# Will this change to a Trainium2 kernel pass its check?

The kernel runs 3 model parts in a row (stable3, qwenmoe, mobilellm) on the 8 cores of one Trainium2 chip. It is written with Tile and Bass and kept as a source tree under src/, which a build step joins into one file. The check builds it, runs it in the instruction-level simulator with the race detector on, and compares the outputs with a reference. The source before the change passes.

## The change

~~~diff
--- a/src/common/consts.py
+++ b/src/common/consts.py
@@ -1,15 +1,15 @@
 import numpy as np
 from concourse import bass
 from concourse.masks import make_identity
-from src.common.base import BF, CORES, F32, P, Buf
+from src.common.base import BF, CORES, F32, P, Bank, Buf
 EPS = 1e-06
 BUFFERS = [
     Buf("c.eye", (P,), BF, "setup", "end"),
     Buf("c.ones", (P,), BF, "setup", "end"),
     Buf("c.who", (4,), F32, "setup", "end"),
     Buf("c.eps", (1,), F32, "setup", "end"),
-    Buf("c.spare", (1,), F32, "setup", "end", 1),
 ]
+BANKS = [Bank("warm", 1, (512,))]
 def who_table():
     table = np.zeros((CORES, P, 4), np.float32)
     table[0::2, :, 0] = 1.0
@@ -22,10 +22,11 @@
     nc.vector.memset(cx.ones[:], 1.0)
     cx.eps = cx.arena.sb("c.eps")
     nc.vector.memset(cx.eps[:], EPS)
-    cx.spare = cx.arena.sb("c.spare")
+def identify(cx):
+    nc = cx.nc
+    cx.pool_id, cx.dve_id = nc.gpsimd.partition_id(), nc.vector.partition_id()
     cx.who = cx.arena.sb("c.who")
     table = nc.inline_tensor(who_table(), name="who_table")
-    cx.pid = nc.scalar.partition_id()
-    nc.scalar.dma_start(out=cx.who[:], in_=table[bass.ds(cx.pid, 1), :, :].rearrange("c p f -> (c p) f"))
+    nc.gpsimd.dma_start(out=cx.who[:], in_=table[bass.ds(cx.pool_id, 1), :, :].rearrange("c p f -> (c p) f"))
     cx.is_even = cx.who[:, 0:1]
 
--- a/src/common/tables.py
+++ b/src/common/tables.py
@@ -1,8 +1,5 @@
-from src.common.base import ACT
-def preload(cx, func):
-    cx.nc.scalar.activation(cx.spare[:], cx.eps[:1], func)
 def silu(cx):
-    preload(cx, ACT.Silu)
+    cx.nc.scalar.preload_act_table_set("silu_and_others")
 def log_exp(cx):
-    preload(cx, ACT.Ln)
+    cx.nc.scalar.preload_act_table_set("natural_log_exp_and_others")
 
--- /dev/null
+++ b/src/common/warm.py
@@ -0,0 +1,5 @@
+def warm(cx, count, columns=128):
+    bank = cx.arena.ps("warm")
+    for _ in range(count):
+        cx.nc.tensor.matmul(bank[:, :columns], cx.eye[:], cx.eye[:, :columns], start=True, stop=True)
+
--- a/src/mobilellm/mlp.py
+++ b/src/mobilellm/mlp.py
@@ -26,7 +26,8 @@
     bank = a.ps("m.down")
     for j in range(J):
         for m in range(M):
-            nc.tensor.matmul(bank[:, j], cx.stream["m.down"][:, m, j::J], cx.m_hid[:, m], start=m == 0, stop=m == M - 1)
+            w = cx.stream["m.down"][:, m, 128 * j : 128 * (j + 1)]
+            nc.tensor.matmul(bank[:, j], w, cx.m_hid[:, m], start=m == 0, stop=m == M - 1)
     cx.stream.retire("m.down")
     cx.m_part = a.sb("m.part")
     nc.vector.tensor_copy(cx.m_part[:], bank[:])
--- a/src/mobilellm/oproj.py
+++ b/src/mobilellm/oproj.py
@@ -6,7 +6,7 @@
     for j in range(J):
         for c in range(6):
             rows = 128 if c < 3 else 64
-            nc.tensor.matmul(bank[:, j], w[:rows, c, j::J], cx.m_mix[:rows, c], start=c == 0, stop=c == 5)
+            nc.tensor.matmul(bank[:, j], w[:rows, c, 128 * j : 128 * (j + 1)], cx.m_mix[:rows, c], start=c == 0, stop=c == 5)
     cx.stream.retire("m.wo")
     cx.x3_part = a.sb("x3.part")
     out = cx.x3_part[:].rearrange("p (j t) -> p j t", t=12)
--- a/src/mobilellm/output.py
+++ b/src/mobilellm/output.py
@@ -6,7 +6,7 @@
     nc = cx.nc
     cx.y2_own = cx.arena.sb("y2.own")
     flat = cx.x3[:].rearrange("p j t -> p (j t)")
-    nc.gpsimd.tensor_copy(cx.y2_own[:], flat[:, bass.ds(nc.gpsimd.partition_id() * 54, 54)])
+    nc.gpsimd.tensor_copy(cx.y2_own[:], flat[:, bass.ds(cx.pool_id * 54, 54)])
 def share(cx):
     part = cx.m_part[:].rearrange("p j t -> p (j t)").rearrange("p (S f) -> p S f", S=8)
     cx.y2_slots = cx.exchange.send("y2.slots", part)
@@ -18,7 +18,7 @@
     cx.y2 = cx.exchange.send("y2", mine[:])[:].rearrange("p S f -> p (S f)").rearrange("p (j t) -> p j t", j=J)
 def rows(cx):
     y = cx.arena.sb("m.y")
-    view = y[:].rearrange("t (p j) -> t j p", j=J)
+    view = y[:].rearrange("t (j p) -> t j p", p=128)
     def place(i, n, bank):
         (cx.nc.scalar.copy if i else cx.nc.vector.tensor_copy)(view[:, i : i + n], bank)
     to_rows(cx, ["m.out0", "m.out3"], [cx.y2[:, j] for j in range(J)], 5, place)
--- a/src/mobilellm/plan.py
+++ b/src/mobilellm/plan.py
@@ -3,24 +3,24 @@
 from src.common.stream import Load, pieces
 from src.mobilellm.config import COUPLES, D, E, G, HID, J, KV, M, Q, ROWS, S, T
 BUFFERS = [
-    Buf("m.g", (2, J), BF, "setup", "m.mlp"),
-    Buf("m.cs", (2, 32), BF, "setup", "prepare"),
+    Buf("m.grows", (128,), BF, "s.norm", "prepare", 2 * J),
+    Buf("m.g", (2, J), BF, "prepare", "m.mlp"),
+    Buf("m.cs", (2, 32), BF, "s.norm", "prepare"),
     Buf("m.rope", (2, 2, 128), BF, "prepare", "m.rotate"),
     Buf("m.roll", (3, 64), BF, "prepare", "prepare"),
     Buf("m.pick", (KV, ROWS), BF, "prepare", "m.newvals", 12),
     Buf("m.qblk", (COUPLES, ROWS), BF, "prepare", "m.scores"),
     Buf("m.kT", (COUPLES, S + 2), BF, "m.keys", "m.scores"),
     Buf("m.own", (J, 12), F32, "m.qkv", "m.oproj"),
-    Buf("m.xg", (J, 12), BF, "m.qkv", "m.newvals"),
-    Buf("m.sq", (J, 12), BF, "m.qkv", "m.newvals"),
-    Buf("m.r", (12,), F32, "m.qkv", "m.newvals"),
-    Buf("m.rcol", (1,), F32, "m.newvals", "m.newvals", 12),
-    Buf("m.qk", (7, 12), BF, "prepare", "m.rotate"),
+    Buf("m.xg", (J, 12), BF, "m.qkv", "m.qkv"),
+    Buf("m.sq", (J, 12), BF, "m.qkv", "m.qkv"),
+    Buf("m.r", (12,), F32, "m.qkv", "m.qkv"),
+    Buf("m.qkv", (9, 12), BF, "prepare", "m.newvals"),
     Buf("m.v", (KV * E,), BF, "m.newvals", "m.newvals", 12),
     Buf("m.vrows", (E,), BF, "m.newvals", "m.values", ROWS),
-    Buf("m.top", (4,), F32, "m.scores", "m.weights", ROWS),
-    Buf("m.exp", (S + 2,), F32, "m.scores", "m.weights", ROWS),
-    Buf("m.prob", (S + 2,), BF, "m.scores", "m.weights", ROWS),
+    Buf("m.top", (4,), F32, "m.softmax", "m.weights", ROWS),
+    Buf("m.exp", (S + 2,), F32, "m.softmax", "m.weights", ROWS),
+    Buf("m.prob", (S + 2,), BF, "m.softmax", "m.weights", ROWS),
     Buf("m.diag", (ROWS,), BF, "m.weights", "m.values", ROWS),
     Buf("m.pT", (2, ROWS), BF, "m.weights", "m.values", 96),
     Buf("m.mix", (6, 12), BF, "m.values", "m.oproj"),
@@ -45,9 +45,9 @@
     Bank("m.kT1", 1, (5, S), BF),
     Bank("m.kT2", 2, (5, S), BF),
     Bank("m.stats", 3, (12,)),
-    Bank("m.rcol", 4, (1,), F32, 12),
-    Bank("m.qk", 2, (7, 12)),
-    Bank("m.v", 5, (KV * E,), F32, 12),
+    Bank("m.gT", 6, (2 * J,), BF),
+    Bank("m.qkv", 2, (9, 12)),
+    Bank("m.v", 5, (KV * E,), BF, 12),
     Bank("m.newk", 1, (2, 12)),
     Bank("m.rope", 3, (6, 12)),
     Bank("m.vrows", 5, (E,), F32, ROWS),
@@ -64,7 +64,7 @@
     Bank("m.out3", 3, (8, 128), BF, T),
 ]
 def _rows(name):
-    return lambda ins: ins[f"mobilellm_{name}"][:, :].rearrange("(p j) f -> p j f", j=J)
+    return lambda ins: ins[f"mobilellm_{name}"][:, :].rearrange("(j p) f -> p j f", p=128)
 def _cache(name, half):
     def source(ins):
         past = ins[f"mobilellm_{name}_past"][6 * half : 6 * half + 6, :, :, :]
--- a/src/mobilellm/prepare.py
+++ b/src/mobilellm/prepare.py
@@ -2,11 +2,16 @@
 from src.mobilellm.config import COUPLES, E, J, KV, ROWS, S, SCALE
 def load(cx):
     nc, a = cx.nc, cx.arena
-    cx.m_g, cx.m_cs = a.sb("m.g"), a.sb("m.cs")
+    cx.m_grows, cx.m_cs = a.sb("m.grows"), a.sb("m.cs")
     for i, name in enumerate(("mobilellm_g_a", "mobilellm_g_m")):
-        nc.gpsimd.dma_start(out=cx.m_g[:, i], in_=cx.ins[name].rearrange("(p j) -> p j", j=J))
+        nc.gpsimd.dma_start(out=cx.m_grows[J * i : J * (i + 1)], in_=cx.ins[name].rearrange("(j p) -> j p", p=128))
     for i, name in enumerate(("mobilellm_cos", "mobilellm_sin")):
         nc.gpsimd.dma_start(out=cx.m_cs[:, i], in_=cx.ins[name][0:1, :].to_broadcast([128, 32]))
+def gains(cx):
+    bank = cx.arena.ps("m.gT")
+    cx.nc.tensor.transpose(bank[:], cx.m_grows[:], cx.eye[: 2 * J, : 2 * J])
+    cx.m_g = cx.arena.sb("m.g")
+    cx.nc.vector.tensor_copy(cx.m_g[:].rearrange("p i j -> p (i j)"), bank[:])
 def rope_matrix(cx):
     nc = cx.nc
     cx.m_rope = cx.arena.sb("m.rope")
@@ -31,9 +36,9 @@
     for kv in range(KV):
         out = cx.m_pick[:, kv].rearrange("b (c k g) -> b c k g", k=KV, g=3)[:, :, kv]
         nc.gpsimd.tensor_copy(out, cx.eye[:12, :12].unsqueeze(2).to_broadcast([12, 12, 3]))
-    cx.m_qblk, cx.m_qk = cx.arena.sb("m.qblk"), cx.arena.sb("m.qk")
+    cx.m_qblk, cx.m_qkv = cx.arena.sb("m.qblk"), cx.arena.sb("m.qkv")
     nc.gpsimd.memset(cx.m_qblk[:], 0.0)
-    nc.gpsimd.memset(cx.m_qk[64:, 5:7], 0.0)
+    nc.gpsimd.memset(cx.m_qkv[64:, 6:9], 0.0)
 def pair(c, half):
     return 3 * c + half if c < 12 else 3 * (c - 12) + 2 + 18 * half
 def keys(cx):
--- a/src/mobilellm/qkv.py
+++ b/src/mobilellm/qkv.py
@@ -1,5 +1,5 @@
 from src.common.base import ACT, ALU
-from src.common.norms import row_rms, rsqrt
+from src.common.norms import row_rms
 from src.common.views import strided
 from src.mobilellm.config import D, E, G, J, KV, ROWS, S
 def tokens(cx):
@@ -9,33 +9,31 @@
     nc.scalar.activation(cx.m_sq[:], cx.x2[:], ACT.Square)
     nc.scalar.copy(cx.m_own[:], cx.x2[:])
 def _weights(cx, m, j):
-    q, k = cx.stream["m.q"][:, j], cx.stream["m.k"][:, j]
-    if m < 4:
-        return q[:, 128 * m : 128 * (m + 1)]
-    return k[:, 0:128] if m == 4 else q[:, 512:576] if m == 5 else k[:, 128:192]
+    name, lo, hi = [*[("q", 128 * i, 128 * i + 128) for i in range(4)], ("k", 0, 128), ("v", 0, 128), ("q", 512, 576), ("k", 128, 192), ("v", 128, 192)][m]
+    return cx.stream[f"m.{name}"][:, j, lo:hi]
 def project(cx):
     nc, a = cx.nc, cx.arena
-    bank, cx.m_r = a.ps("m.qk"), a.sb("m.r")
-    for m in range(7):
-        rows = 128 if m < 5 else 64
+    bank, cx.m_r = a.ps("m.qkv"), a.sb("m.r")
+    for m in range(9):
+        rows = 128 if m < 6 else 64
         for j in range(J):
             nc.tensor.matmul(bank[:rows, m], _weights(cx, m, j), cx.m_xg[:, j], start=j == 0, stop=j == J - 1)
         if m == 0:
             row_rms(cx, cx.m_r[:], a.ps("m.stats")[:], cx.m_sq, J, D)
-    cx.stream.retire("m.q", "m.k")
-    for rows, span in ((128, slice(0, 5)), (64, slice(5, 7))):
+    cx.stream.retire("m.q", "m.k", "m.v")
+    for rows, span in ((128, slice(0, 6)), (64, slice(6, 9))):
         n = span.stop - span.start
         r = cx.m_r[:rows].unsqueeze(1).to_broadcast([rows, n, 12])
-        nc.vector.tensor_tensor(cx.m_qk[:rows, span], bank[:rows, span], r, ALU.mult)
+        nc.vector.tensor_tensor(cx.m_qkv[:rows, span], bank[:rows, span], r, ALU.mult)
 TURNS = [
     (slice(0, 2), 0, slice(0, 3, 2), 0, 0),
     (slice(0, 1), 1, slice(1, 2), 0, 0),
     (slice(1, 3), 1, slice(0, 3, 2), 1, 1),
     (slice(2, 3), 0, slice(1, 2), 1, 1),
-    (slice(3, 6, 2), 0, slice(3, 6, 2), 0, 1),
+    (slice(3, 7, 3), 0, slice(3, 6, 2), 0, 1),
     (slice(3, 4), 1, slice(4, 5), 0, 1),
 ]
-KEY_TURNS = [(slice(4, 5), 0, slice(0, 1), 0, 0), (slice(4, 5), 1, slice(0, 1), 1, 1), (slice(6, 7), 0, slice(1, 2), 0, 1)]
+KEY_TURNS = [(slice(4, 5), 0, slice(0, 1), 0, 0), (slice(4, 5), 1, slice(0, 1), 1, 1), (slice(7, 8), 0, slice(1, 2), 0, 1)]
 def rotate(cx):
     nc, a = cx.nc, cx.arena
     qbank, kbank = a.ps("m.rope"), a.ps("m.newk")
@@ -43,7 +41,7 @@
         for src, half, to, first, last in turns:
             out = slice(64 * first, 64 * last + 64)
             w = cx.m_rope[:, which, half, : out.stop - out.start]
-            nc.tensor.matmul(bank[out, to], w, cx.m_qk[:, src], start=True, stop=True)
+            nc.tensor.matmul(bank[out, to], w, cx.m_qkv[:, src], start=True, stop=True)
     flat, step = cx.m_qblk[:].rearrange("p c r -> p (c r)"), ROWS + KV * G
     nc.scalar.copy(cx.m_kT[:, 0:12, S], kbank[:, 0])
     for half in range(2):
@@ -56,15 +54,10 @@
             nc.vector.tensor_copy(strided(flat[p], base, [[step, n], [1, G]]), src.rearrange("p g b -> p b g"))
 def new_values(cx):
     nc, a = cx.nc, cx.arena
-    rbank, vbank = a.ps("m.rcol"), a.ps("m.v")
-    for j in range(J):
-        nc.tensor.matmul(rbank[:], cx.m_sq[:, j], cx.ones[:, 0:1], start=j == 0, stop=j == J - 1)
-    for j in range(J):
-        nc.tensor.matmul(vbank[:], cx.m_xg[:, j], cx.stream["m.v"][:, j], start=j == 0, stop=j == J - 1)
-    cx.stream.retire("m.v")
-    rcol, v = a.sb("m.rcol"), a.sb("m.v")
-    rsqrt(cx, rcol[:], rbank[:], 1.0 / D, cx.eps[:12])
-    nc.vector.tensor_scalar(v[:], vbank[:], rcol[:], None, ALU.mult)
+    vbank, v = a.ps("m.v"), a.sb("m.v")
+    nc.tensor.transpose(vbank[:, 0:128], cx.m_qkv[:, 5], cx.eye[:])
+    nc.tensor.transpose(vbank[:, 128:192], cx.m_qkv[:64, 8], cx.eye[:64, :64])
+    nc.scalar.copy(v[:], vbank[:])
     bank = a.ps("m.vrows")
     for kv in range(KV):
         nc.tensor.matmul(bank[:], cx.m_pick[:, kv], v[:, E * kv : E * (kv + 1)], start=kv == 0, stop=kv == KV - 1)
--- a/src/qwenmoe/down.py
+++ b/src/qwenmoe/down.py
@@ -1,9 +1,7 @@
 from src.common.evac import spread
 from src.common.matmul import accumulate
-from src.qwenmoe.config import A, EXPERTS, J, NEXT, NEXT_T, ROWS
+from src.qwenmoe.config import A, EXPERTS, J, NEXT_T, ROWS
 PLACES = [("q.y0", 0, 5), ("q.y1", 5, 4), ("q.y2", 9, 4), ("q.y3", 13, 3)]
-def _columns(w, j):
-    return w[:, j:NEXT:A] if j < A else w[:, NEXT + 128 * (j - A) : NEXT + 128 * (j - A + 1)]
 def _jobs(cx, e, c, blocks):
     rows = ROWS[c]
     w = cx.stream[f"q.down{e}{c}"][:rows]
@@ -11,7 +9,7 @@
         for j in range(first, first + n):
             if j in blocks:
                 out, first_of_bank = cx.q_banks[name][:, j - first], e == 0 and c == 0 and j == first
-                yield out, _columns(w, j), cx.q_hid[:rows, e, c], first_of_bank, e == EXPERTS - 1 and c == 2
+                yield out, w[:, 128 * j : 128 * (j + 1)], cx.q_hid[:rows, e, c], first_of_bank, e == EXPERTS - 1 and c == 2
 def down(cx):
     cx.q_banks = {name: cx.arena.ps(name) for name, _, _ in PLACES}
     for e in range(EXPERTS):
--- a/src/qwenmoe/norm.py
+++ b/src/qwenmoe/norm.py
@@ -15,7 +15,7 @@
         nc.tensor.matmul(bank[:, e], cx.q_gates[:, e : e + 1].to_broadcast([T, 128]), cx.eye[:T, :T], start=True, stop=True)
     cx.q_gatesB, cx.q_pick = a.sb("q.gatesB"), a.sb("q.pick")
     nc.vector.tensor_copy(cx.q_gatesB[:], bank[:])
-    nc.gpsimd.tensor_copy(cx.q_pick[:], cx.eye[:T, bass.ds(nc.gpsimd.partition_id() // 2 * 12, 12)])
+    nc.gpsimd.tensor_copy(cx.q_pick[:], cx.eye[:T, bass.ds(cx.pool_id // 2 * 12, 12)])
 def norm(cx):
     nc, a = cx.nc, cx.arena
     cx.q_xg, cx.q_sq = a.sb("q.xg"), a.sb("q.sq")
--- a/src/qwenmoe/output.py
+++ b/src/qwenmoe/output.py
@@ -1,14 +1,15 @@
 from src.common.base import ALU
 from src.common.exchange import fold
 from src.common.transpose import to_rows
-from src.qwenmoe.config import A, J, NEXT, T
+from src.qwenmoe.config import A, J
 def share(cx):
     cx.x2_slots = cx.exchange.send("x2", cx.x2_part[:])
 def take(cx):
     cx.x2 = bank = cx.arena.ps("x2.sum")
     fold(cx, bank[:], cx.x2_slots, last=False)
     for j in range(A):
-        cx.nc.tensor.matmul(bank[:, j], cx.y0[:, j:NEXT:A], cx.q_pick[:], start=False, stop=j == A - 1, skip_group_check=True)
+        block = cx.y0[:, 128 * j : 128 * (j + 1)]
+        cx.nc.tensor.matmul(bank[:, j], block, cx.q_pick[:], start=False, stop=j == A - 1, skip_group_check=True)
 def send_rest(cx):
     cx.y1_slots = cx.exchange.send("y1.slots", cx.q_part[:].rearrange("p (R j) t -> p R (j t)", R=8))
 def sum_rest(cx):
@@ -16,19 +17,12 @@
     bank, mine = a.ps("y1.sum"), a.sb("y1.mine")
     fold(cx, bank[:], cx.y1_slots)
     nc.vector.tensor_copy(mine[:], bank[:])
-    cx.y1 = cx.exchange.send("y1", mine[:])[:].rearrange("p R (j t) -> p (R j) t", t=T)
+    cx.y1 = cx.exchange.send("y1", mine[:])[:].rearrange("p R (j t) -> p (R j) t", j=2)
 def rows(cx):
-    cx.q_y = y = cx.arena.sb("q.y")
-    def view(tile, i, n):
-        if i < A:
-            return tile[:, :NEXT].rearrange("t (p j) -> t j p", j=A)[:, i : i + n]
-        return tile[:, NEXT + 128 * (i - A) : NEXT + 128 * (i - A + n)].rearrange("t (j p) -> t j p", p=128)
+    y = cx.arena.sb("q.y")
     def place(i, n, bank):
-        for lo, hi in ((i, min(i + n, A)), (max(i, A), i + n)):
-            if lo < hi:
-                part = bank[:, lo - i : hi - i]
-                cx.nc.vector.tensor_tensor(view(y, lo, hi - lo), part, view(cx.y0, lo, hi - lo), ALU.add)
+        out, x = (tile[:, 128 * i : 128 * (i + n)].rearrange("t (j p) -> t j p", p=128) for tile in (y, cx.y0))
+        cx.nc.vector.tensor_tensor(out, bank, x, ALU.add)
     to_rows(cx, ["q.out6", "q.out7"], [cx.y1[:, j] for j in range(J)], 8, place)
-def store(cx):
-    cx.nc.sync.dma_start(out=cx.outs[1][:, :], in_=cx.q_y[:])
+    cx.nc.sync.dma_start(out=cx.outs[1][:, :], in_=y[:])
 
--- a/src/qwenmoe/plan.py
+++ b/src/qwenmoe/plan.py
@@ -12,7 +12,7 @@
     Buf("q.tmp0", (3, T), F32, "q.gateup0", "q.gateup3"),
     Buf("q.tmp1", (3, T), F32, "q.gateup0", "q.gateup3"),
     Buf("q.hid", (EXPERTS, 3, T), BF, "q.norm", "q.down"),
-    Buf("q.pick", (12,), BF, "prepare", "x2", T),
+    Buf("q.pick", (12,), BF, "prepare", "x2.take", T),
     Buf("x2.part", (CORES, A * 12), BF, "q.down", "x2"),
     Buf("q.part", (J, T), BF, "q.keep", "y1.sum"),
     Buf("y1.mine", (192,), BF, "y1.sum", "y1.rows"),
@@ -40,12 +40,12 @@
                 def source(ins, name=name, e=e, half=half):
                     w = ins[f"qwenmoe_w_{name}"][e] if e < ROUTED else ins[f"qwenmoe_w_s{name[0]}"][:, :]
                     return w.rearrange("(p j) f -> p j f", j=J)[:, HALF * half : HALF * (half + 1)]
-                yield Load(f"q.{name}{e}{half}", (HALF, F), pieces(128, HALF, 4, source))
+                yield Load(f"q.{name}{e}{half}", (HALF, F), pieces(128, HALF, 2, source))
 def down_loads():
     for e in range(EXPERTS):
         for c, rows in enumerate(ROWS):
             def source(ins, e=e, c=c, rows=rows):
                 w = ins["qwenmoe_w_down"][e] if e < ROUTED else ins["qwenmoe_w_sd"][:, :]
                 return w[128 * c : 128 * c + rows, :]
-            yield Load(f"q.down{e}{c}", (D,), pieces(rows, D, D // 2, source))
+            yield Load(f"q.down{e}{c}", (D,), pieces(rows, D, D, source))
 
--- a/src/schedule.py
+++ b/src/schedule.py
@@ -4,6 +4,7 @@
 from src.common.arena import Arena
 from src.common.exchange import Exchange
 from src.common.stream import Stream
+from src.common.warm import warm
 from src.mobilellm import attend as m_attend
 from src.mobilellm import mlp as m_mlp
 from src.mobilellm import oproj as m_oproj
@@ -39,12 +40,12 @@
     cx.exchange = Exchange(cx, cx.stack, ROUTES)
 ROUTES = [*s_plan.ROUTES, *q_plan.ROUTES, *m_plan.ROUTES]
 BUFFERS = [*consts.BUFFERS, *s_plan.BUFFERS, *q_plan.BUFFERS, *m_plan.BUFFERS, *(r.buffer() for r in ROUTES)]
-BANKS = [*s_plan.BANKS, *q_plan.BANKS, *m_plan.BANKS]
+BANKS = [*consts.BANKS, *s_plan.BANKS, *q_plan.BANKS, *m_plan.BANKS]
 SCHEDULE = (
-    ("setup", open_exchange, s_norm.load, consts.setup, q_norm.load, m_prepare.load, start_stream, tables.log_exp),
-    ("s.norm", s_norm.norm, tables.silu),
+    ("setup", tables.log_exp, open_exchange, s_norm.load, q_norm.load, consts.setup, start_stream, partial(warm, count=80)),
+    ("s.norm", s_norm.norm, tables.silu, m_prepare.load, consts.identify),
     ("s.gateup", s_gateup.gateup),
-    ("prepare", s_norm.residual, q_norm.prepare, m_prepare.rope_matrix, m_prepare.picks, tables.log_exp),
+    ("prepare", s_norm.residual, q_norm.prepare, m_prepare.gains, m_prepare.rope_matrix, m_prepare.picks, tables.log_exp),
     ("s.down", s_down.down),
     ("x1", s_output.share),
     ("q.norm", q_norm.norm, q_gateup.start, partial(q_gateup.matmuls, name="gate", e=0)),
@@ -52,18 +53,19 @@
     ("q.gateup0", partial(q_gateup.matmuls, name="up", e=0), partial(q_gateup.unit, e=0)),
     ("x1b", s_output.share_rest),
     ("q.gateup1", partial(q_gateup.expert, e=1)),
+    ("q.gateup2", partial(q_gateup.expert, e=2)),
     ("s.out", s_output.rows),
-    ("q.gateup2", partial(q_gateup.expert, e=2)),
     ("q.gateup3", partial(q_gateup.expert, e=3), tables.log_exp),
     ("q.down", q_down.down),
     ("x2", q_output.share),
+    ("q.keep", q_down.keep, q_output.send_rest),
     ("m.keys", m_prepare.keys),
-    ("q.keep", q_down.keep, q_output.send_rest),
     ("x2.take", q_output.take),
     ("m.qkv", m_qkv.tokens, m_qkv.project),
     ("m.rotate", m_qkv.rotate),
-    ("m.scores", m_attend.scores, m_attend.softmax_rows),
+    ("m.scores", m_attend.scores),
     ("m.newvals", m_qkv.new_values),
+    ("m.softmax", m_attend.softmax_rows),
     ("m.weights", m_attend.weights),
     ("m.values", m_attend.values),
     ("m.oproj", m_oproj.oproj),
@@ -72,7 +74,7 @@
     ("x3.take", m_oproj.take),
     ("m.mlp", m_mlp.norm, tables.silu, m_output.own, m_mlp.gateup, m_mlp.down),
     ("m.out", m_output.share),
-    ("y1.rows", q_output.rows, s_output.store, q_output.store),
+    ("y1.rows", s_output.rest_rows, q_output.rows),
     ("m.sum", m_output.total),
     ("m.rows", m_output.rows),
     ("end",),
--- a/src/stable3/norm.py
+++ b/src/stable3/norm.py
@@ -1,11 +1,12 @@
 from concourse import bass
 from src.common.base import ACT, ALU
 from src.common.norms import rsqrt
-from src.stable3.config import A, B, K, NEXT, T
+from src.stable3.config import A, B, D, K, NEXT, T
 def load(cx):
     nc, a = cx.nc, cx.arena
     cx.s_x = a.sb("s.x")
-    nc.sync.dma_start(out=cx.s_x[:], in_=cx.ins["stable3_x"][:, :])
+    for part in (slice(0, 1024), slice(1024, D)):
+        nc.sync.dma_start(out=cx.s_x[:, part], in_=cx.ins["stable3_x"][:, part])
     cx.s_gb = a.sb("s.gb")
     for i, name in enumerate(("stable3_g_m", "stable3_b_m")):
         nc.scalar.dma_start(out=cx.s_gb[:, i], in_=cx.ins[name].rearrange("(p k) -> p k", k=K))
@@ -36,7 +37,7 @@
     nc, a = cx.nc, cx.arena
     own, bank, rest = a.sb("s.own"), a.ps("s.ownT"), a.ps("s.restT")
     blocks = cx.s_x[:, :NEXT].rearrange("t (p j) -> t j p", j=A)
-    nc.gpsimd.tensor_copy(own[:], blocks[:, bass.ds(nc.gpsimd.partition_id() * 2, 2)])
+    nc.gpsimd.tensor_copy(own[:], blocks[:, bass.ds(cx.pool_id * 2, 2)])
     for j in range(B):
         nc.tensor.transpose(rest[:, j], cx.s_x[:, NEXT + 128 * j : NEXT + 128 * (j + 1)], cx.eye[:T, :T])
     for j in range(2):
--- a/src/stable3/output.py
+++ b/src/stable3/output.py
@@ -1,6 +1,5 @@
 from concourse import bass
 from src.common.exchange import fold
-from src.common.transpose import to_rows
 from src.stable3.config import A, B, NEXT, T
 def share(cx):
     nc, a = cx.nc, cx.arena
@@ -16,19 +15,21 @@
     nc, a = cx.nc, cx.arena
     bank, mine = a.ps("x1b.sum"), a.sb("x1b.mine")
     fold(cx, bank[:], cx.x1b_slots)
-    own = cx.s_restT[:, bass.ds(nc.vector.partition_id(), 1)].rearrange("p c t -> p (c t)")
+    own = cx.s_restT[:, bass.ds(cx.dve_id, 1)].rearrange("p c t -> p (c t)")
     nc.vector.tensor_add(mine[:], bank[:], own)
     cx.x1b = cx.exchange.send("x1b", mine[:])[:].rearrange("p (j h) t -> p j (h t)", h=2)
 def rows(cx):
-    cx.y0 = y = cx.arena.sb("s.y")
-    strided = y[:, :NEXT].rearrange("t (p j) -> t j p", j=A)
-    def place(i, n, bank):
-        if i < A:
-            (cx.nc.scalar.copy if i else cx.nc.vector.tensor_copy)(strided[:, i : i + n], bank)
-        else:
-            cx.nc.vector.tensor_copy(y[:, NEXT:].rearrange("t (j p) -> t j p", p=128), bank)
-    blocks = [cx.x1[:, j] for j in range(A)] + [cx.x1b[:, j] for j in range(B)]
-    to_rows(cx, ["s.out6", "s.out7"], blocks, 8, place)
-def store(cx):
+    nc = cx.nc
+    cx.y0 = cx.arena.sb("s.y")
+    for q in range(4):
+        bank = cx.arena.ps(f"s.rows{4 + q % 2}")
+        for j in range(A):
+            nc.tensor.matmul(bank[:, j::A], cx.x1[:, j], cx.eye[:, 32 * q : 32 * (q + 1)], start=True, stop=True)
+        (nc.scalar.copy if q % 2 else nc.vector.tensor_copy)(cx.y0[:, 512 * q : 512 * (q + 1)], bank[:])
+def rest_rows(cx):
+    bank = cx.arena.ps("s.rest")
+    for j in range(B):
+        cx.nc.tensor.transpose(bank[:, j], cx.x1b[:, j], cx.eye[:])
+    cx.nc.vector.tensor_copy(cx.y0[:, NEXT:].rearrange("t (j p) -> t j p", p=128), bank[:])
     cx.nc.sync.dma_start(out=cx.outs[0][:, :], in_=cx.y0[:])
 
--- a/src/stable3/plan.py
+++ b/src/stable3/plan.py
@@ -38,19 +38,20 @@
     Bank("s.yb", 0, (4, T)),
     Bank("x1.sum", 3, (192,)),
     Bank("x1b.sum", 3, (48,)),
-    Bank("s.out6", 6, (8, 128), BF, T),
-    Bank("s.out7", 7, (8, 128), BF, T),
+    Bank("s.rows4", 4, (512,), F32, T),
+    Bank("s.rows5", 5, (512,), F32, T),
+    Bank("s.rest", 7, (B, 128), BF, T),
 ]
 def gate_up_loads():
     for k in range(0, K, STEP):
         for name in ("gate", "up"):
             def source(ins, name=name, k=k):
                 return ins[f"stable3_w_{name}"][:, :].rearrange("(p k) f -> p k f", k=K)[:, k : k + STEP]
-            yield Load(f"s.{name}{k}", (STEP, F), pieces(128, STEP, 2, source))
+            yield Load(f"s.{name}{k}", (STEP, F), pieces(128, STEP, 1, source))
 def down_loads():
     for c in range(CHUNKS):
         rows = 128 if c < FULL else REST
         def source(ins, c=c, rows=rows):
             return ins["stable3_w_down"][128 * c : 128 * c + rows, :]
-        yield Load(f"s.down{c}", (D,), pieces(rows, D, D // 2, source))
+        yield Load(f"s.down{c}", (D,), pieces(rows, D, D, source))
 
~~~

## Review

The diff changes buffer lifetimes, moves steps in the schedule, changes weight layouts and adds a warm bank. How does src/common/arena.py place SBUF buffers and PSUM banks, and what does it do when two lifetimes meet?

~~~text
$ cat -n src/common/arena.py | sed -n '1,38p'
1	from src.common.base import P
2	RING = 146 * 1024
3	TOTAL = 206 * 1024
4	BANK = 2048
5	def pack(buffers, stages):
6	    at = {s: i for i, s in enumerate(stages)}
7	    life = {b.name: (at[b.born], at[b.dies]) for b in buffers}
8	    placed, where = [], {}
9	    for b in sorted(buffers, key=lambda b: (life[b.name][0] - life[b.name][1], -b.bytes, b.name)):
10	        lo, hi = life[b.name]
11	        start = 0
12	        for off, size, first, last in sorted(placed):
13	            if first <= hi and lo <= last and off < start + b.bytes and start < off + size:
14	                start = off + size
15	        placed.append((start, b.bytes, lo, hi))
16	        where[b.name] = start
17	        assert RING + start + b.bytes <= TOTAL, f"SBUF plan: {b.name} ends at {RING + start + b.bytes}"
18	    return where
19	class Arena:
20	    def __init__(self, tc, stack, buffers, banks, stages):
21	        self.sbuf = stack.enter_context(tc.sbuf_pool(name="arena", bufs=1))
22	        self.psum = stack.enter_context(tc.psum_pool(name="banks", bufs=1))
23	        self.buffers = {b.name: b for b in buffers}
24	        self.banks = {b.name: b for b in banks}
25	        assert len(self.buffers) == len(buffers) and len(self.banks) == len(banks)
26	        self.where = pack(buffers, stages)
27	        self.made = 0
28	    def tag(self, name):
29	        self.made += 1
30	        return f"{name}_{self.made}".replace(".", "_")
31	    def sb(self, name):
32	        b = self.buffers[name]
33	        return self.sbuf.tile([b.parts, *b.shape], b.dtype, offset=RING + self.where[name], name=self.tag(name))
34	    def ring(self, name, shape, dtype, offset, parts=P):
35	        return self.sbuf.tile([parts, *shape], dtype, offset=offset, name=self.tag(name))
36	    def ps(self, name):
37	        b = self.banks[name]
38	        return self.psum.tile([b.parts, *b.shape], b.dtype, offset=b.bank * BANK, name=self.tag(name))
~~~

The diff alters the pieces argument of several loads. How does src/common/stream.py cut a load into pieces, place it in SBUF, choose its queue and retire it?

~~~text
$ cat -n src/common/stream.py | sed -n '1,49p'
1	from src.common.arena import RING
2	from src.common.base import BF
3	IN_FLIGHT = 5
4	class Load:
5	    def __init__(self, name, shape, pieces):
6	        self.name, self.shape, self.pieces = name, tuple(shape), list(pieces)
7	    @property
8	    def bytes(self):
9	        n = 2
10	        for d in self.shape:
11	            n *= d
12	        return -(-n // 32) * 32
13	def pieces(rows, total, step, source):
14	    for i in range(0, total, step):
15	        cut = slice(i, min(i + step, total))
16	        yield 0, rows, lambda t, cut=cut: t[:, cut], lambda ins, cut=cut: source(ins)[:, cut]
17	class Stream:
18	    def __init__(self, cx, loads):
19	        self.cx, self.loads, self.tiles = cx, loads, {}
20	        self.sems = [cx.tc.alloc_semaphore(f"stream{i}") for i in range(IN_FLIGHT)]
21	        self.next, self.live, self.head = 0, [], 0
22	        self.advance()
23	    def fits(self, start, size):
24	        return all(start + size <= a or b <= start for a, b, _ in self.live)
25	    def advance(self):
26	        while self.next < len(self.loads):
27	            load = self.loads[self.next]
28	            start = self.head if self.head + load.bytes <= RING else 0
29	            if not self.fits(start, load.bytes):
30	                return
31	            self.live.append((start, start + load.bytes, load.name))
32	            self.head = start + load.bytes
33	            self.tiles[load.name] = self.issue(load, start)
34	            self.next += 1
35	    def issue(self, load, start):
36	        cx, sem = self.cx, self.sems[self.next % IN_FLIGHT]
37	        tile = cx.arena.ring(load.name, load.shape, BF, start)
38	        with cx.tc.tile_critical(done={(sem, 16 * len(load.pieces)): [tile]}, name=f"load {load.name}"):
39	            for lo, hi, view, source in load.pieces:
40	                cx.nc.sync.dma_start(out=view(tile[lo:hi]), in_=source(cx.ins)).then_inc(sem, 16)
41	        return tile
42	    def __getitem__(self, name):
43	        assert name in self.tiles, f"{name} is not loaded yet; live: {[n for _, _, n in self.live]}"
44	        return self.tiles[name]
45	    def retire(self, *names):
46	        for name in names:
47	            del self.tiles[name]
48	        self.live = [x for x in self.live if x[2] not in names]
49	        self.advance()
~~~

src/common/arena.py packs SBUF by stage life but gives banks by a fixed number with no life check of its own, so the numbers in the plans are compared here. Which banks, buffers, routes and loads does src/qwenmoe/plan.py name, and over which stages?

~~~text
$ cat -n src/qwenmoe/plan.py | sed -n '1,50p'
1	from src.common.base import BF, CORES, F32, Bank, Buf
2	from src.common.exchange import Route
3	from src.common.stream import Load, pieces
4	from src.qwenmoe.config import A, D, EXPERTS, F, J, ROUTED, ROWS, T
5	BUFFERS = [
6	    Buf("q.gates", (ROUTED,), BF, "setup", "prepare", T),
7	    Buf("q.g", (J,), BF, "setup", "q.norm"),
8	    Buf("q.gatesB", (ROUTED, T), F32, "prepare", "q.factors"),
9	    Buf("q.xg", (J, T), BF, "q.norm", "q.gateup3"),
10	    Buf("q.sq", (J, T), BF, "q.norm", "q.factors"),
11	    Buf("q.r", (EXPERTS, T), F32, "q.factors", "q.gateup3"),
12	    Buf("q.tmp0", (3, T), F32, "q.gateup0", "q.gateup3"),
13	    Buf("q.tmp1", (3, T), F32, "q.gateup0", "q.gateup3"),
14	    Buf("q.hid", (EXPERTS, 3, T), BF, "q.norm", "q.down"),
15	    Buf("q.pick", (12,), BF, "prepare", "x2", T),
16	    Buf("x2.part", (CORES, A * 12), BF, "q.down", "x2"),
17	    Buf("q.part", (J, T), BF, "q.keep", "y1.sum"),
18	    Buf("y1.mine", (192,), BF, "y1.sum", "y1.rows"),
19	    Buf("q.y", (D,), BF, "y1.rows", "end", T),
20	]
21	ROUTES = [Route("x2", "scatter", A * 12, alone=True), Route("y1.slots", "scatter", 192), Route("y1", "gather", 192)]
22	BANKS = [
23	    Bank("q.gatesB", 6, (ROUTED, T)),
24	    Bank("q.stats", 3, (T,)),
25	    *[Bank(f"q.gu{b}", b, (3, T)) for b in range(3)],
26	    Bank("q.y0", 4, (5, T)),
27	    Bank("q.y1", 5, (4, T)),
28	    Bank("q.y2", 6, (4, T)),
29	    Bank("q.y3", 7, (3, T)),
30	    Bank("x2.sum", 0, (A, 12)),
31	    Bank("y1.sum", 6, (192,)),
32	    Bank("q.out6", 6, (8, 128), BF, T),
33	    Bank("q.out7", 7, (8, 128), BF, T),
34	]
35	HALF = J // 2
36	def gate_up_loads():
37	    for e in range(EXPERTS):
38	        for name in ("gate", "up"):
39	            for half in range(2):
40	                def source(ins, name=name, e=e, half=half):
41	                    w = ins[f"qwenmoe_w_{name}"][e] if e < ROUTED else ins[f"qwenmoe_w_s{name[0]}"][:, :]
42	                    return w.rearrange("(p j) f -> p j f", j=J)[:, HALF * half : HALF * (half + 1)]
43	                yield Load(f"q.{name}{e}{half}", (HALF, F), pieces(128, HALF, 4, source))
44	def down_loads():
45	    for e in range(EXPERTS):
46	        for c, rows in enumerate(ROWS):
47	            def source(ins, e=e, c=c, rows=rows):
48	                w = ins["qwenmoe_w_down"][e] if e < ROUTED else ins["qwenmoe_w_sd"][:, :]
49	                return w[128 * c : 128 * c + rows, :]
50	            yield Load(f"q.down{e}{c}", (D,), pieces(rows, D, D // 2, source))
~~~

The diff changes the banks and the buffers of mobilellm the most. Which banks, buffers, routes and loads does src/mobilellm/plan.py name before the change, and over which stages?

~~~text
$ cat -n src/mobilellm/plan.py | sed -n '1,80p'
1	from src.common.base import BF, F32, Bank, Buf
2	from src.common.exchange import Route
3	from src.common.stream import Load, pieces
4	from src.mobilellm.config import COUPLES, D, E, G, HID, J, KV, M, Q, ROWS, S, T
5	BUFFERS = [
6	    Buf("m.g", (2, J), BF, "setup", "m.mlp"),
7	    Buf("m.cs", (2, 32), BF, "setup", "prepare"),
8	    Buf("m.rope", (2, 2, 128), BF, "prepare", "m.rotate"),
9	    Buf("m.roll", (3, 64), BF, "prepare", "prepare"),
10	    Buf("m.pick", (KV, ROWS), BF, "prepare", "m.newvals", 12),
11	    Buf("m.qblk", (COUPLES, ROWS), BF, "prepare", "m.scores"),
12	    Buf("m.kT", (COUPLES, S + 2), BF, "m.keys", "m.scores"),
13	    Buf("m.own", (J, 12), F32, "m.qkv", "m.oproj"),
14	    Buf("m.xg", (J, 12), BF, "m.qkv", "m.newvals"),
15	    Buf("m.sq", (J, 12), BF, "m.qkv", "m.newvals"),
16	    Buf("m.r", (12,), F32, "m.qkv", "m.newvals"),
17	    Buf("m.rcol", (1,), F32, "m.newvals", "m.newvals", 12),
18	    Buf("m.qk", (7, 12), BF, "prepare", "m.rotate"),
19	    Buf("m.v", (KV * E,), BF, "m.newvals", "m.newvals", 12),
20	    Buf("m.vrows", (E,), BF, "m.newvals", "m.values", ROWS),
21	    Buf("m.top", (4,), F32, "m.scores", "m.weights", ROWS),
22	    Buf("m.exp", (S + 2,), F32, "m.scores", "m.weights", ROWS),
23	    Buf("m.prob", (S + 2,), BF, "m.scores", "m.weights", ROWS),
24	    Buf("m.diag", (ROWS,), BF, "m.weights", "m.values", ROWS),
25	    Buf("m.pT", (2, ROWS), BF, "m.weights", "m.values", 96),
26	    Buf("m.mix", (6, 12), BF, "m.values", "m.oproj"),
27	    Buf("x3.part", (J * 12,), BF, "m.oproj", "x3"),
28	    Buf("x3", (J, T), F32, "x3.take", "m.out"),
29	    Buf("m.xg3", (J, T), BF, "m.mlp", "m.mlp"),
30	    Buf("m.sq3", (J, T), BF, "m.mlp", "m.mlp"),
31	    Buf("m.r3", (T,), F32, "m.mlp", "m.mlp"),
32	    Buf("m.tmp", (M, T), F32, "m.mlp", "m.mlp"),
33	    Buf("m.hid", (M, T), BF, "m.mlp", "m.mlp"),
34	    Buf("m.part", (J, T), BF, "m.mlp", "m.sum"),
35	    Buf("y2.own", (J * 6,), F32, "m.mlp", "m.sum"),
36	    Buf("y2.mine", (J * 6,), BF, "m.sum", "m.rows"),
37	    Buf("m.y", (D,), BF, "m.rows", "end", T),
38	]
39	ROUTES = [
40	    Route("x3.slots", "gather", J * 12, alone=True),
41	    Route("y2.slots", "scatter", J * 6, alone=True),
42	    Route("y2", "gather", J * 6),
43	]
44	BANKS = [
45	    Bank("m.kT1", 1, (5, S), BF),
46	    Bank("m.kT2", 2, (5, S), BF),
47	    Bank("m.stats", 3, (12,)),
48	    Bank("m.rcol", 4, (1,), F32, 12),
49	    Bank("m.qk", 2, (7, 12)),
50	    Bank("m.v", 5, (KV * E,), F32, 12),
51	    Bank("m.newk", 1, (2, 12)),
52	    Bank("m.rope", 3, (6, 12)),
53	    Bank("m.vrows", 5, (E,), F32, ROWS),
54	    Bank("m.scores", 4, (S + 2,), F32, ROWS),
55	    Bank("m.pT", 3, (2, ROWS), BF, 96),
56	    Bank("m.mix", 0, (ROWS,)),
57	    Bank("m.o", 5, (J, 12)),
58	    Bank("m.stats3", 3, (T,)),
59	    Bank("m.gate", 1, (M, T)),
60	    Bank("m.up", 2, (M, T)),
61	    Bank("m.down", 4, (J, T)),
62	    Bank("y2.sum", 5, (J * 6,)),
63	    Bank("m.out0", 0, (8, 128), BF, T),
64	    Bank("m.out3", 3, (8, 128), BF, T),
65	]
66	def _rows(name):
67	    return lambda ins: ins[f"mobilellm_{name}"][:, :].rearrange("(p j) f -> p j f", j=J)
68	def _cache(name, half):
69	    def source(ins):
70	        past = ins[f"mobilellm_{name}_past"][6 * half : 6 * half + 6, :, :, :]
71	        return past.rearrange("b k (p i) e -> p (b k) (i e)", i=2)
72	    return source
73	def _o(kv):
74	    return lambda ins: ins["mobilellm_w_o"][:, :].rearrange("(k g e) d -> k e g d", k=KV, g=G)[kv]
75	def key_loads():
76	    for half in range(2):
77	        yield Load(f"m.keys{half}", (6 * KV, 2 * E), pieces(96, 6 * KV, 9, _cache("k", half)))
78	def qkv_loads():
79	    yield Load("m.q", (J, Q), pieces(128, J, 3, _rows("w_q")))
80	    yield Load("m.k", (J, KV * E), pieces(128, J, 9, _rows("w_k")))
~~~

Exchanges pass data between cores by semaphore, and the diff reorders several of the steps around them. How does src/common/exchange.py send, count and wait?

~~~text
$ cat -n src/common/exchange.py | sed -n '1,26p'
1	from src.common.base import BF, CORES, GROUPS, Buf
2	class Route:
3	    def __init__(self, name, kind, f, alone=False):
4	        self.name, self.kind, self.f, self.alone = name, kind, f, alone
5	    def buffer(self):
6	        return Buf(self.name, (CORES, self.f), BF, "setup", "end")
7	WORDS = {
8	    "scatter": dict(rearrange="R p S f -> S p R f"),
9	    "gather": dict(repeat="R p f -> S p R f"),
10	}
11	class Exchange:
12	    def __init__(self, cx, stack, routes):
13	        self.cx, self.routes = cx, {r.name: (i, r) for i, r in enumerate(routes)}
14	        self.dests = {r.name: cx.arena.sb(r.name) for r in routes}
15	        self.handle = stack.enter_context(
16	            cx.tc.collective(replica_groups=GROUPS, shared_outs=[d[:] for d in self.dests.values()], sems=len(routes))
17	        )
18	    def send(self, name, source):
19	        i, route = self.routes[name]
20	        dest, sem = self.dests[name], self.handle.sems[i]
21	        n = self.handle.remote_dma_broadcast_einops(dest[:], source, remote_sem=sem, **WORDS[route.kind])
22	        self.handle.wait_inc(sem, n, acquire=[dest[:]], block_collective=route.alone)
23	        return dest
24	def fold(cx, bank, slots, last=True):
25	    for r in range(CORES):
26	        cx.nc.tensor.matmul(bank, cx.eye[:], slots[:, r], start=r == 0, stop=last and r == CORES - 1, skip_group_check=not last)
~~~

src/common/stream.py reuses five semaphores with a done count of 16 per piece, and the change alters those piece counts; src/common/exchange.py has one semaphore per route. What do the docs say about a semaphore shared by several transfers in flight?

~~~text
$ grep -rnE 'preload_act_table|partition_id|tile_critical|in flight|block_collective|done=' docs
(library or docs, not printed)
~~~

The grep showed docs/trainium-docs/programming-models/02-tile.md lines 86 to 160 on critical sections and done counts. Open hazards: stream semaphores with new piece counts, bank overlap at 1, 4, 5, 6 and 7, SBUF lives, table presets, and layout agreement. Does Tile order sections sharing one semaphore?

~~~text
$ cat -n docs/trainium-docs/programming-models/02-tile.md | sed -n '78,157p'
(library or docs, not printed)
~~~

For sections with done=, docs line 147 states that values count from section entry, and line 157 that an increment of a listed semaphore waits for the count of the section before. Layout agreement is open for mobilellm. The change edits projection, rotation and new values in src/mobilellm/qkv.py. Which views and sources do the unchanged lines between the edits use, for example the place of cx.x2 and of the new key columns?

~~~text
$ cat -n src/mobilellm/qkv.py | sed -n '1,72p'
1	from src.common.base import ACT, ALU
2	from src.common.norms import row_rms, rsqrt
3	from src.common.views import strided
4	from src.mobilellm.config import D, E, G, J, KV, ROWS, S
5	def tokens(cx):
6	    nc, a = cx.nc, cx.arena
7	    cx.m_own, cx.m_xg, cx.m_sq = a.sb("m.own"), a.sb("m.xg"), a.sb("m.sq")
8	    nc.vector.tensor_tensor(cx.m_xg[:], cx.x2[:], cx.m_g[:, 0].unsqueeze(2).to_broadcast([128, J, 12]), ALU.mult)
9	    nc.scalar.activation(cx.m_sq[:], cx.x2[:], ACT.Square)
10	    nc.scalar.copy(cx.m_own[:], cx.x2[:])
11	def _weights(cx, m, j):
12	    q, k = cx.stream["m.q"][:, j], cx.stream["m.k"][:, j]
13	    if m < 4:
14	        return q[:, 128 * m : 128 * (m + 1)]
15	    return k[:, 0:128] if m == 4 else q[:, 512:576] if m == 5 else k[:, 128:192]
16	def project(cx):
17	    nc, a = cx.nc, cx.arena
18	    bank, cx.m_r = a.ps("m.qk"), a.sb("m.r")
19	    for m in range(7):
20	        rows = 128 if m < 5 else 64
21	        for j in range(J):
22	            nc.tensor.matmul(bank[:rows, m], _weights(cx, m, j), cx.m_xg[:, j], start=j == 0, stop=j == J - 1)
23	        if m == 0:
24	            row_rms(cx, cx.m_r[:], a.ps("m.stats")[:], cx.m_sq, J, D)
25	    cx.stream.retire("m.q", "m.k")
26	    for rows, span in ((128, slice(0, 5)), (64, slice(5, 7))):
27	        n = span.stop - span.start
28	        r = cx.m_r[:rows].unsqueeze(1).to_broadcast([rows, n, 12])
29	        nc.vector.tensor_tensor(cx.m_qk[:rows, span], bank[:rows, span], r, ALU.mult)
30	TURNS = [
31	    (slice(0, 2), 0, slice(0, 3, 2), 0, 0),
32	    (slice(0, 1), 1, slice(1, 2), 0, 0),
33	    (slice(1, 3), 1, slice(0, 3, 2), 1, 1),
34	    (slice(2, 3), 0, slice(1, 2), 1, 1),
35	    (slice(3, 6, 2), 0, slice(3, 6, 2), 0, 1),
36	    (slice(3, 4), 1, slice(4, 5), 0, 1),
37	]
38	KEY_TURNS = [(slice(4, 5), 0, slice(0, 1), 0, 0), (slice(4, 5), 1, slice(0, 1), 1, 1), (slice(6, 7), 0, slice(1, 2), 0, 1)]
39	def rotate(cx):
40	    nc, a = cx.nc, cx.arena
41	    qbank, kbank = a.ps("m.rope"), a.ps("m.newk")
42	    for bank, which, turns in ((kbank, 1, KEY_TURNS), (qbank, 0, TURNS)):
43	        for src, half, to, first, last in turns:
44	            out = slice(64 * first, 64 * last + 64)
45	            w = cx.m_rope[:, which, half, : out.stop - out.start]
46	            nc.tensor.matmul(bank[out, to], w, cx.m_qk[:, src], start=True, stop=True)
47	    flat, step = cx.m_qblk[:].rearrange("p c r -> p (c r)"), ROWS + KV * G
48	    nc.scalar.copy(cx.m_kT[:, 0:12, S], kbank[:, 0])
49	    for half in range(2):
50	        p = slice(64 * half, 64 * half + 64)
51	        nc.scalar.copy(cx.m_kT[p, 12:18, S], kbank[p, 1, 6 * half : 6 * half + 6])
52	        for base, n, src in (
53	            (3 * half, 12, qbank[p, 0:3, :]),
54	            (12 * ROWS + 6 + 54 * half, 6, qbank[p, 3:6, 6 * half : 6 * half + 6]),
55	        ):
56	            nc.vector.tensor_copy(strided(flat[p], base, [[step, n], [1, G]]), src.rearrange("p g b -> p b g"))
57	def new_values(cx):
58	    nc, a = cx.nc, cx.arena
59	    rbank, vbank = a.ps("m.rcol"), a.ps("m.v")
60	    for j in range(J):
61	        nc.tensor.matmul(rbank[:], cx.m_sq[:, j], cx.ones[:, 0:1], start=j == 0, stop=j == J - 1)
62	    for j in range(J):
63	        nc.tensor.matmul(vbank[:], cx.m_xg[:, j], cx.stream["m.v"][:, j], start=j == 0, stop=j == J - 1)
64	    cx.stream.retire("m.v")
65	    rcol, v = a.sb("m.rcol"), a.sb("m.v")
66	    rsqrt(cx, rcol[:], rbank[:], 1.0 / D, cx.eps[:12])
67	    nc.vector.tensor_scalar(v[:], vbank[:], rcol[:], None, ALU.mult)
68	    bank = a.ps("m.vrows")
69	    for kv in range(KV):
70	        nc.tensor.matmul(bank[:], cx.m_pick[:, kv], v[:, E * kv : E * (kv + 1)], start=kv == 0, stop=kv == KV - 1)
71	    cx.m_vrows = a.sb("m.vrows")
72	    nc.scalar.copy(cx.m_vrows[:], bank[:])
~~~

Which values do the stable3 config lines give for D, A, T, K, STEP, CHUNKS and B, to check the row views, bank widths and pieces?

~~~text
$ grep -rnE '^[A-Z_, ]+ = .*' src/stable3/config.py
1:T, D, EPS = 96, 2560, 1e-06
2:K = D // 128
3:F = 6912 // 8
4:FULL, REST = divmod(F, 128)
5:CHUNKS = FULL + 1
6:ROWS = [128] * FULL + [REST]
7:NEXT = 2048
8:A, B = NEXT // 128, (D - NEXT) // 128
9:STEP = 4
10:ALL = ("core_a", "core_b", "hbm")
11:SPEC = {
~~~

A of stable3 is 16. The qwenmoe norm file uses the constants and the pick tile in prepare, and its load now precedes consts.setup. Which engines and tiles do load, prepare, norm and factors in src/qwenmoe/norm.py touch?

~~~text
$ cat -n src/qwenmoe/norm.py | sed -n '1,31p'
1	from concourse import bass
2	from src.common.base import ACT, ALU
3	from src.common.norms import row_rms
4	from src.qwenmoe.config import D, J, ROUTED, T
5	def load(cx):
6	    nc, a = cx.nc, cx.arena
7	    cx.q_g = a.sb("q.g")
8	    nc.scalar.dma_start(out=cx.q_g[:], in_=cx.ins["qwenmoe_g_m"].rearrange("(p j) -> p j", j=J))
9	    cx.q_gates = a.sb("q.gates")
10	    nc.scalar.dma_start(out=cx.q_gates[:], in_=cx.ins["qwenmoe_gates"][:, :])
11	def prepare(cx):
12	    nc, a = cx.nc, cx.arena
13	    bank = a.ps("q.gatesB")
14	    for e in range(ROUTED):
15	        nc.tensor.matmul(bank[:, e], cx.q_gates[:, e : e + 1].to_broadcast([T, 128]), cx.eye[:T, :T], start=True, stop=True)
16	    cx.q_gatesB, cx.q_pick = a.sb("q.gatesB"), a.sb("q.pick")
17	    nc.vector.tensor_copy(cx.q_gatesB[:], bank[:])
18	    nc.gpsimd.tensor_copy(cx.q_pick[:], cx.eye[:T, bass.ds(nc.gpsimd.partition_id() // 2 * 12, 12)])
19	def norm(cx):
20	    nc, a = cx.nc, cx.arena
21	    cx.q_xg, cx.q_sq = a.sb("q.xg"), a.sb("q.sq")
22	    for j in range(0, J, 4):
23	        g = cx.q_g[:, j : j + 4].unsqueeze(2).to_broadcast([128, 4, T])
24	        nc.vector.tensor_tensor(cx.q_xg[:, j : j + 4], cx.x1[:, j : j + 4], g, ALU.mult)
25	    nc.scalar.activation(cx.q_sq[:], cx.x1, ACT.Square)
26	def factors(cx):
27	    nc, a = cx.nc, cx.arena
28	    cx.q_r = r = a.sb("q.r")
29	    row_rms(cx, r[:, ROUTED], a.ps("q.stats")[:], cx.q_sq, J, D)
30	    row = r[:, ROUTED].unsqueeze(1).to_broadcast([128, ROUTED, T])
31	    nc.vector.tensor_tensor(r[:, :ROUTED], cx.q_gatesB[:], row, ALU.mult)
~~~

src/qwenmoe/norm.py writes the pick tile in prepare and issues its loads on nc.scalar; bank 6 is free for m.gT after the gatesB copy. The table presets are open. Does lib name silu_and_others, or the handling of the preload in Tile?

~~~text
$ grep -rnE 'silu_and_others|preload_act_table|act_table_set|ActFuncSet' lib/concourse
(library or docs, not printed)
~~~

lib/concourse/act_sets.py names silu_and_others at line 427, and line 20 speaks of loads inserted where a function is missing. Does that header say that each activation gets a table load when its function is missing from the loaded set?

~~~text
$ cat -n lib/concourse/act_sets.py | sed -n '1,60p'
(library or docs, not printed)
~~~

By lib/concourse/act_sets.py lines 19 to 21, a Bass kernel gets a table load wherever the loaded set may lack a needed function, so the presets are likely harmless. The held partition id is still open. Does the changed kernel pass the check?

## Verdict

1. The change makes mobilellm features contiguous, builds V with Q and K, moves steps, and recuts loads.
2. Layout: m.g, _rows, wo, m.down, take, q.down and both row views all use 128*j+p. In stable3 rows, column 512q+16p+j equals the old p*16+j order, since A is 16. Closed.
3. V: blocks 5 and 8 of m.qkv hold its 192 columns, scaled by m.r; turns 3 and 6, and key block 7, match the new numbering. Closed.
4. Banks: m.gT takes 6 after q_norm.prepare copied q.gatesB; s.rows4 and s.rows5 precede q.down, whose tiles take 4 and 5; m.scores stays in 4 while new_values uses 5.
5. Lives: m.xg, m.sq and m.r are read in m.qkv alone after the edit; q.pick now reaches x2.take. The SBUF total was not summed in full; an overflow is unlikely.
6. Stream counts: done uses len(load.pieces), src/common/stream.py line 38, and 02-tile.md lines 147 and 157 make the values of done= sections relative and hold the increments of these loads until the count of the section before completes. Closed.
7. Exchanges: send order is unchanged, each route has its own semaphore, and x1b is waited for by its later reader. Closed.
8. Weightiest risk: partition ids kept in cx across steps. It stays open, likely harmless. In a Bass kernel, table loads are placed where a needed function may be missing. Outcome: passes.

Forecast: passes.

## The check

~~~text
tile_stack_stable3_qwenmoe_mobilellm.py: 36 modules, 1099 lines
Relative error of output 0 in the simulator: 3.004e-03
Relative error of output 1 in the simulator: 4.558e-03
Relative error of output 2 in the simulator: 5.898e-03
1 passed
~~~

## What the pass rests on

The changed kernel passed, with output errors up to 5.898e-03. Softmax now stands after new_values in the schedule, so the scores in bank 4 are still to be read when new_values takes bank 5. What does lib/concourse/tile_rust.pyi say of tiles placed at an explicit offset over an older tile?

~~~text
$ grep -rnE 'offset|overlap|tile slot|released' lib/concourse/tile_rust.pyi
(library or docs, not printed)
~~~

What do the Tile pages say on tiles with offset=, on releases, and on a read of a tile after another tile took its bytes?

~~~text
$ grep -rnE 'offset=|potentially conflicting|uninitialized|tile slot|older tile|stale' docs/trainium-docs/programming-models/02-tile.md
(library or docs, not printed)
~~~

How do the lines for m.scores, m.v, m.vrows and m.qkv read in src/mobilellm/plan.py, and at which line numbers do they stand?

~~~text
$ grep -rnE '"m\.(scores|v|vrows|qkv|gT|newk|softmax)"' src
src/mobilellm/plan.py:12:    Buf("m.qblk", (COUPLES, ROWS), BF, "prepare", "m.scores"),
src/mobilellm/plan.py:13:    Buf("m.kT", (COUPLES, S + 2), BF, "m.keys", "m.scores"),
src/mobilellm/plan.py:14:    Buf("m.own", (J, 12), F32, "m.qkv", "m.oproj"),
src/mobilellm/plan.py:15:    Buf("m.xg", (J, 12), BF, "m.qkv", "m.qkv"),
src/mobilellm/plan.py:16:    Buf("m.sq", (J, 12), BF, "m.qkv", "m.qkv"),
src/mobilellm/plan.py:17:    Buf("m.r", (12,), F32, "m.qkv", "m.qkv"),
src/mobilellm/plan.py:18:    Buf("m.qkv", (9, 12), BF, "prepare", "m.newvals"),
src/mobilellm/plan.py:19:    Buf("m.v", (KV * E,), BF, "m.newvals", "m.newvals", 12),
src/mobilellm/plan.py:20:    Buf("m.vrows", (E,), BF, "m.newvals", "m.values", ROWS),
src/mobilellm/plan.py:21:    Buf("m.top", (4,), F32, "m.softmax", "m.weights", ROWS),
src/mobilellm/plan.py:22:    Buf("m.exp", (S + 2,), F32, "m.softmax", "m.weights", ROWS),
src/mobilellm/plan.py:23:    Buf("m.prob", (S + 2,), BF, "m.softmax", "m.weights", ROWS),
src/mobilellm/plan.py:48:    Bank("m.gT", 6, (2 * J,), BF),
src/mobilellm/plan.py:49:    Bank("m.qkv", 2, (9, 12)),
src/mobilellm/plan.py:50:    Bank("m.v", 5, (KV * E,), BF, 12),
src/mobilellm/plan.py:51:    Bank("m.newk", 1, (2, 12)),
src/mobilellm/plan.py:53:    Bank("m.vrows", 5, (E,), F32, ROWS),
src/mobilellm/plan.py:54:    Bank("m.scores", 4, (S + 2,), F32, ROWS),
src/mobilellm/plan.py:81:    yield Load("m.v", (J, KV * E), pieces(128, J, 9, _rows("w_v")))
src/mobilellm/prepare.py:11:    bank = cx.arena.ps("m.gT")
src/mobilellm/prepare.py:39:    cx.m_qblk, cx.m_qkv = cx.arena.sb("m.qblk"), cx.arena.sb("m.qkv")
src/mobilellm/attend.py:5:    bank = cx.arena.ps("m.scores")
src/mobilellm/qkv.py:16:    bank, cx.m_r = a.ps("m.qkv"), a.sb("m.r")
src/mobilellm/qkv.py:23:    cx.stream.retire("m.q", "m.k", "m.v")
src/mobilellm/qkv.py:39:    qbank, kbank = a.ps("m.rope"), a.ps("m.newk")
src/mobilellm/qkv.py:57:    vbank, v = a.ps("m.v"), a.sb("m.v")
src/mobilellm/qkv.py:61:    bank = a.ps("m.vrows")
src/mobilellm/qkv.py:64:    cx.m_vrows = a.sb("m.vrows")
src/schedule.py:64:    ("m.qkv", m_qkv.tokens, m_qkv.project),
src/schedule.py:66:    ("m.scores", m_attend.scores),
src/schedule.py:68:    ("m.softmax", m_attend.softmax_rows),
~~~

By 02-tile.md line 48, the first write of a tile placed with offset= is held until the last use of the tiles that were written there before, so a bank move need not fail. The renumbered half blocks need cleared rows instead. Which partitions and columns of m.qkv do project and rotate write and read?

~~~text
$ cat -n src/mobilellm/qkv.py | sed -n '11,60p'
11	def _weights(cx, m, j):
12	    name, lo, hi = [*[("q", 128 * i, 128 * i + 128) for i in range(4)], ("k", 0, 128), ("v", 0, 128), ("q", 512, 576), ("k", 128, 192), ("v", 128, 192)][m]
13	    return cx.stream[f"m.{name}"][:, j, lo:hi]
14	def project(cx):
15	    nc, a = cx.nc, cx.arena
16	    bank, cx.m_r = a.ps("m.qkv"), a.sb("m.r")
17	    for m in range(9):
18	        rows = 128 if m < 6 else 64
19	        for j in range(J):
20	            nc.tensor.matmul(bank[:rows, m], _weights(cx, m, j), cx.m_xg[:, j], start=j == 0, stop=j == J - 1)
21	        if m == 0:
22	            row_rms(cx, cx.m_r[:], a.ps("m.stats")[:], cx.m_sq, J, D)
23	    cx.stream.retire("m.q", "m.k", "m.v")
24	    for rows, span in ((128, slice(0, 6)), (64, slice(6, 9))):
25	        n = span.stop - span.start
26	        r = cx.m_r[:rows].unsqueeze(1).to_broadcast([rows, n, 12])
27	        nc.vector.tensor_tensor(cx.m_qkv[:rows, span], bank[:rows, span], r, ALU.mult)
28	TURNS = [
29	    (slice(0, 2), 0, slice(0, 3, 2), 0, 0),
30	    (slice(0, 1), 1, slice(1, 2), 0, 0),
31	    (slice(1, 3), 1, slice(0, 3, 2), 1, 1),
32	    (slice(2, 3), 0, slice(1, 2), 1, 1),
33	    (slice(3, 7, 3), 0, slice(3, 6, 2), 0, 1),
34	    (slice(3, 4), 1, slice(4, 5), 0, 1),
35	]
36	KEY_TURNS = [(slice(4, 5), 0, slice(0, 1), 0, 0), (slice(4, 5), 1, slice(0, 1), 1, 1), (slice(7, 8), 0, slice(1, 2), 0, 1)]
37	def rotate(cx):
38	    nc, a = cx.nc, cx.arena
39	    qbank, kbank = a.ps("m.rope"), a.ps("m.newk")
40	    for bank, which, turns in ((kbank, 1, KEY_TURNS), (qbank, 0, TURNS)):
41	        for src, half, to, first, last in turns:
42	            out = slice(64 * first, 64 * last + 64)
43	            w = cx.m_rope[:, which, half, : out.stop - out.start]
44	            nc.tensor.matmul(bank[out, to], w, cx.m_qkv[:, src], start=True, stop=True)
45	    flat, step = cx.m_qblk[:].rearrange("p c r -> p (c r)"), ROWS + KV * G
46	    nc.scalar.copy(cx.m_kT[:, 0:12, S], kbank[:, 0])
47	    for half in range(2):
48	        p = slice(64 * half, 64 * half + 64)
49	        nc.scalar.copy(cx.m_kT[p, 12:18, S], kbank[p, 1, 6 * half : 6 * half + 6])
50	        for base, n, src in (
51	            (3 * half, 12, qbank[p, 0:3, :]),
52	            (12 * ROWS + 6 + 54 * half, 6, qbank[p, 3:6, 6 * half : 6 * half + 6]),
53	        ):
54	            nc.vector.tensor_copy(strided(flat[p], base, [[step, n], [1, G]]), src.rearrange("p g b -> p b g"))
55	def new_values(cx):
56	    nc, a = cx.nc, cx.arena
57	    vbank, v = a.ps("m.v"), a.sb("m.v")
58	    nc.tensor.transpose(vbank[:, 0:128], cx.m_qkv[:, 5], cx.eye[:])
59	    nc.tensor.transpose(vbank[:, 128:192], cx.m_qkv[:64, 8], cx.eye[:64, :64])
60	    nc.scalar.copy(v[:], vbank[:])
~~~

Line 44 reads columns 6 and 7 at full height, while line 27 writes only their lower 64 partitions. Which lines of src/ touch m_qkv, so that each writer of its upper 64 partitions in columns 6 to 8 is in view?

~~~text
$ grep -rnE 'm_qkv\b' src
src/mobilellm/prepare.py:39:    cx.m_qblk, cx.m_qkv = cx.arena.sb("m.qblk"), cx.arena.sb("m.qkv")
src/mobilellm/prepare.py:41:    nc.gpsimd.memset(cx.m_qkv[64:, 6:9], 0.0)
src/mobilellm/qkv.py:27:        nc.vector.tensor_tensor(cx.m_qkv[:rows, span], bank[:rows, span], r, ALU.mult)
src/mobilellm/qkv.py:44:            nc.tensor.matmul(bank[out, to], w, cx.m_qkv[:, src], start=True, stop=True)
src/mobilellm/qkv.py:58:    nc.tensor.transpose(vbank[:, 0:128], cx.m_qkv[:, 5], cx.eye[:])
src/mobilellm/qkv.py:59:    nc.tensor.transpose(vbank[:, 128:192], cx.m_qkv[:64, 8], cx.eye[:64, :64])
src/schedule.py:14:from src.mobilellm import qkv as m_qkv
src/schedule.py:64:    ("m.qkv", m_qkv.tokens, m_qkv.project),
src/schedule.py:65:    ("m.rotate", m_qkv.rotate),
src/schedule.py:67:    ("m.newvals", m_qkv.new_values),
~~~

The grep shows two writers of m.qkv: the memset at src/mobilellm/prepare.py line 41 and the product at src/mobilellm/qkv.py line 27, which fills 64 rows of columns 6 to 8. Does the check notice the rotation reading upper rows of column 7 when the memset keeps its former range 5:7?

The buffer choice tried is the range of m.qkv that is cleared. With V projected beside Q and K, the half blocks of Q and K moved from columns 5 and 6 to columns 6 and 7, and that of V was added in column 8. The product at src/mobilellm/qkv.py line 27 writes partitions 0 to 63 of these columns, while the matmul at line 44 reads all 128 partitions of columns 6 and 7. The memset at src/mobilellm/prepare.py line 41 supplies the rest. With the former range 5:7, the upper half of column 7 has no writer, so the key turn should make a bad read.

~~~diff
--- a/src/mobilellm/prepare.py
+++ b/src/mobilellm/prepare.py
@@ -38,7 +38,7 @@
         nc.gpsimd.tensor_copy(out, cx.eye[:12, :12].unsqueeze(2).to_broadcast([12, 12, 3]))
     cx.m_qblk, cx.m_qkv = cx.arena.sb("m.qblk"), cx.arena.sb("m.qkv")
     nc.gpsimd.memset(cx.m_qblk[:], 0.0)
-    nc.gpsimd.memset(cx.m_qkv[64:, 6:9], 0.0)
+    nc.gpsimd.memset(cx.m_qkv[64:, 5:7], 0.0)
 def pair(c, half):
     return 3 * c + half if c < 12 else 3 * (c - 12) + 2 + 18 * half
 def keys(cx):
~~~

Bad read: the simulator should stop at the matmul of src/mobilellm/qkv.py line 44, in the key turn on column 7, because partitions 64 to 127 there were not written through m.qkv.

~~~text
tile_stack_stable3_qwenmoe_mobilellm.py: 36 modules, 1099 lines
E   concourse.bass_interp.WorkerFailure: Worker process crashed during simulation: 1 (exit code 1), 2 (exit code 1), 3 (exit code 1), 5 (exit code 1), 6 (exit code 1), 7 (exit code 1), 8 (exit code 1)
E   Worker 1 raised RuntimeError: Attempt to read data for sbuf tensor m_qkv_86_887 (id: 80) accessed memory that's potentially conflicting with
E     - s_hT_47_401 (debug: Some(OpDebugInfo(OpDebugInfoData { op_name: None, tensorizer_id: None, filename: Some("tile_stack_stable3_qwenmoe_mobilellm.py"), lineno: Some(101), bass_funcname: Some("common_arena__Arena.sb"), kernel_name: Some("test_tile_stack_stable3_qwenmoe_mobilellm:timed_kernel"), 
E    [len(self.mem_ids) = 140]
E   caused by RuntimeError: in instruction I-2134: OpDebugInfo(OpDebugInfoData { op_name: None, tensorizer_id: None, filename: Some("tile_stack_stable3_qwenmoe_mobilellm.py"), lineno: Some(591), bass_funcname: Some("mobilellm_qkv__rotate"), kernel_name: Some("test_tile_stack_stable3_qwenmoe_mobilellm:timed_kernel"), 
E   (The other workers' errors are in this exception's `raised`, and on stderr.)
1 failed
~~~

## Why

In the version that passed, src/mobilellm/qkv.py line 27 fills partitions 0 to 63 of columns 6 to 8 of m.qkv, and the memset at src/mobilellm/prepare.py line 41 fills partitions 64 to 127. The matmul in rotate, line 44, reads all 128 partitions of columns 6 and 7. With the memset put back to 5:7, the run failed in rotate: a read of m.qkv touched bytes potentially conflicting with s.hT. The message names no column; by the ranges it is column 7. This shows one condition for the pass; the runs do not isolate the moved steps, banks or piece counts. In the versions that passed, the memset covered the upper half of each half-height column that rotate read at full height; where it missed column 7, the check failed.

Read before the verdict: src/common/arena.py:1-38, src/common/stream.py:1-49, src/qwenmoe/plan.py:1-50, src/mobilellm/plan.py:1-80, src/common/exchange.py:1-26, docs/trainium-docs/programming-models/02-tile.md:78-157, src/mobilellm/qkv.py:1-72, src/qwenmoe/norm.py:1-31, lib/concourse/act_sets.py:1-60.
